# Will this change to a Trainium2 kernel pass its check?

The kernel runs 3 model parts in a row (llama1b, internvit, internlm) on the 8 cores of one Trainium2 chip. It is written with Tile and Bass and kept as a source tree under src/, which a build step joins into one file. The check builds it, runs it in the instruction-level simulator with the race detector on, and compares the outputs with a reference. The source before the change passes.

## The change

~~~diff
--- a/src/common/rank0.py
+++ b/src/common/rank0.py
@@ -21,7 +21,7 @@
     for lo, hi, cols in blocks:
         r = first_row(lo)
         pairs.append((lambda rank, lo=lo, hi=hi, cols=cols: out[lo - min(y, 1) : hi - min(y, 1), rank, :, cols], tensor[r : r + 16 * (hi - lo), cols]))
-    got, sent = e.gate("got_" + name, [out]), e.gate("sent_" + name, [tensor])
+    got, sent = e.gate("got_" + name, [out]), e.gate("sent_" + name, [])
     arrivals = ARRIVALS * len(pairs)
     e.pool.wait(*after)
     for arm in g.switch_core_id(n=512):
@@ -37,7 +37,7 @@
         else:
             g.sem_inc(sent.sem, 16 * len(pairs))
     e.at[name, "got"], e.at[name, "sent"] = got.raise_by(arrivals), sent.raise_by(16 * len(pairs))
-    own = e.gate("own_" + name, [out, tensor])
+    own = e.gate("own_" + name, [out])
     e.act.wait(*after)
     for dst, src in pairs:
         e.nc.scalar.dma_start(out=dst(0), in_=src).then_inc(own.sem, 16)
--- a/src/internvit/front.py
+++ b/src/internvit/front.py
@@ -6,7 +6,8 @@
 def spread(e, half):
     a, rw = e.arena, HALF_ROWS[half]
     hs, dst, take = (a.hs2b, a.h2Tb, (0, 48)) if half else (a.hs2a, a.h2Ta, (16, 48))
-    spreading.run(e, [f"h2{half}"], rw, e.at["normed2", half], "internvit_g_a", "internvit_b_a", [(*take, hs[:])], dst, hs, [e.at["l0", "got"]])
+    names = ["h21a", "h21"] if half else ["h20"]
+    spreading.run(e, names, rw, e.at["normed2", half], "internvit_g_a", "internvit_b_a", [(*take, hs[:])], dst, hs, [e.at["l0", "got"]])
 def ones(e):
     nc, a, pool = e.nc, e.arena, e.pool
     pool.wait(e.at["hTB free"])
--- a/src/internvit/project.py
+++ b/src/internvit/project.py
@@ -8,11 +8,19 @@
     w, hT = view(e.stream.tensor("w2_qkvo"), [8, 384]), e.arena.h2Tb if half else e.arena.h2Ta
     u0, u1 = HALVES[half]
     n, per = 128 * (u1 - u0), 16 * (u1 - u0)
-    e.pe.wait(e.at[f"h2{half}", "got"], e.stream.mark["w2_qkvo"])
-    for parts in ([[0], [1], [2]] if half else [[0, 1], [2]]):
-        b = e.banks.next(e.pe)
+    pairs = lambda i, ks: [(w[:, k, 128 * i : 128 * i + 128], hT[:, :, per * k : per * (k + 1)]) for k in ks]
+    groups = [[0], [1], [2]] if half else [[0, 1], [2]]
+    banks, ks = [e.banks.next(e.pe) for _ in groups], range(8)
+    e.pe.wait(e.stream.mark["w2_qkvo"])
+    if half:
+        e.pe.wait(e.at["h21a", "got"])
+        for b, (i,) in zip(banks, groups):
+            chain(e, b.f[:, 0:n], pairs(i, range(4)), stop=False)
+        ks = range(4, 8)
+    e.pe.wait(e.at[f"h2{half}", "got"])
+    for b, parts in zip(banks, groups):
         for c, i in enumerate(parts):
-            done = chain(e, b.f[:, c * n : (c + 1) * n], [(w[:, k, 128 * i : 128 * i + 128], hT[:, :, per * k : per * (k + 1)]) for k in range(8)])
+            done = chain(e, b.f[:, c * n : (c + 1) * n], pairs(i, ks), start=not half)
         for c, i in enumerate(parts):
             src = b.f[:, c * n : (c + 1) * n].rearrange("p (r u i) -> p r u i", r=8, i=16)
             b.free = evacuate(e, src, i, u0, u1 - u0, done, e.dve if parts in ([1], [0, 1]) else e.act)
--- a/src/orders.py
+++ b/src/orders.py
@@ -5,7 +5,7 @@
 HAND_OVER = "L1 L2 L3 L4 L5 a0 n0 R0 p0 r2 a1 n1 r3 r4 p1"
 LAYER2 = """
     r5 Q0 R3 b0 Q1 v0 S0 D0 S1 M0 S2 D1 T0 M1 D2 S3 T1 D3 S4 M2 D4 V0 M3 T2 V1 T3 X0 V2 M4 W0 X1 V3 T4 X2 W1 X3 V4 W2 X4
-    W3 W4 Y0 Y1 r8 N0 r9 r10 P0 b1 r11 N1 r12 P1 U0 r13 G0 U1 Z0 y0 U2 U3 z0 Y2 G1 G2 G3 G4 b2 K0"""
+    W3 W4 Y0 Y1 r8 N0 r9 r10 P0 b1 r11 N1 r12 P1 U0 r13 G0 U1 U2 Z0 y0 U3 Y2 G1 z0 b2 G2 G3 G4 K0"""
 LAYER3 = "K1 Z1 b3 K2 Z2 b4 K3"
 LAST = "J0 J1 O0 O1 b5"
 
--- a/src/steps.py
+++ b/src/steps.py
@@ -56,10 +56,9 @@
         e.nc.scalar.preload_act_table_set(EXP)
 SENDS = {
     "L2": lambda e: tail.send_left(e, 0), "L4": lambda e: tail.send_left(e, 1), "L5": lambda e: tail.send_left(e, 2),
-    "r3": lambda e: tail.send_right(e, 0, 2), "r7": lambda e: tail.send_right(e, 2, 4), "P0": lambda e: tail.send_right(e, 4, 5),
-    "r13": lambda e: tail.send_right(e, 5, 7),
+    "p1": lambda e: tail.send_right(e, 0, 2), "r7": lambda e: tail.send_right(e, 2, 4), "P0": lambda e: tail.send_right(e, 4, 5),
     "W0": lambda e: iv_attention.send(e, 0, 1), "W2": lambda e: iv_attention.send(e, 1, 3), "W4": lambda e: iv_attention.send(e, 3, 5),
-    "G0": lambda e: iv_down.send(e, 0, 1), "G2": lambda e: iv_down.send(e, 1, 3), "G4": lambda e: iv_down.send(e, 3, 5),
+    "G0": lambda e: (iv_down.send(e, 0, 1), tail.send_right(e, 5, 7)), "G2": lambda e: iv_down.send(e, 1, 3), "G4": lambda e: iv_down.send(e, 3, 5),
 }
 TABLES = {"N1": GELU, "U3": SILU}
 def after_late(e, step):
~~~

## Review

The diff makes front.py pass two names, h21a and h21, to spreading.run, and lets project.py wait on e.at["h21a", "got"] before the first four k chunks. This look asks where spreading, h2Tb, hs2b and the h2 gates appear in src/, so that the number of names and the order of receives can be checked.

~~~text
$ grep -rnE 'spreading|h2Tb|h2Ta|hs2a|hs2b|"h2|"sent"|"got"|send_right|send_left' src
src/llama/tail.py:19:def send_left(e, i):
src/llama/tail.py:32:    pieces = lambda q: [(t, a.recvL[:, t - 1, cols[q]], e.at[f"l{(t - 1) // 2}", "got"]) for t in ((1, 2), (3, 4, 5))[half]]
src/llama/tail.py:40:    free = [e.at[PIECE_SENT[i], "sent"], e.at["2values", 4] if i == 4 else None]
src/llama/tail.py:42:def send_right(e, lo, hi):
src/llama/tail.py:44:    after = [e.at["right", hi - 1, q] for q in range(2)] + [e.at["l1", "got"]]
src/llama/tail.py:49:    piece = lambda t, q: (t, a.recvR[:, t + side, 512 * q : 512 * q + 512], e.at[PIECE_SEND[t + side], "got"])
src/llama/attention.py:20:    mix.output(e, C, t, view(e.stream.tensor("w_o"), [2, 2048]), part, [e.stream.mark["w_o"]], [e.at.get((f"o{t - 3}", "sent"))])
src/llama/middle.py:29:        pieces = lambda q: [(3 * half + s, recv[:, s, cols[q]], e.at[f"o{3 * half + s}", "got"]) for s in range(3)]
src/llama/hidden.py:6:    e.pe.wait(e.at[f"h{half}", "got"])
src/llama/hidden.py:18:    sent = [e.at[f"o{t}", "sent"] for t in (3, 4, 5)]
src/internvit/down.py:9:    free = [e.at["r4", "sent"], e.at["r5", "sent"]] if u else [e.at["2values", 4]]
src/internvit/down.py:19:    after = [e.at["down2", hi - 1, q] for q in range(2)] + [e.at["h31", "got"] if lo else None]
src/internvit/tail.py:9:    todo = lambda q: [(u + 1, recv[:, u, cols[q]], e.at[name, "got"]) for u, name in pieces]
src/internvit/project.py:8:    w, hT = view(e.stream.tensor("w2_qkvo"), [8, 384]), e.arena.h2Tb if half else e.arena.h2Ta
src/internvit/project.py:11:    e.pe.wait(e.at[f"h2{half}", "got"], e.stream.mark["w2_qkvo"])
src/internvit/front.py:2:from src.internvit import spread as spreading
src/internvit/front.py:8:    hs, dst, take = (a.hs2b, a.h2Tb, (0, 48)) if half else (a.hs2a, a.h2Ta, (16, 48))
src/internvit/front.py:9:    spreading.run(e, [f"h2{half}"], rw, e.at["normed2", half], "internvit_g_a", "internvit_b_a", [(*take, hs[:])], dst, hs, [e.at["l0", "got"]])
src/internvit/up.py:18:        e.pe.wait(e.at["h30", "got"], e.stream.mark["w2_up"])
src/internvit/up.py:27:        e.pe.wait(e.at["h31a", "got"])
src/internvit/up.py:32:    e.pe.wait(e.at["h31", "got"])
src/internvit/attention.py:11:    softmax.weights(e, C, u, [e.at["r2", "sent"]])
src/internvit/attention.py:21:    after = [e.at["2part", hi - 1, q] for q in range(2)] + [e.at["h21", "got"]]
src/internvit/middle.py:4:from src.internvit import spread as spreading
src/internvit/middle.py:13:    pieces = lambda q: [(u + 1, a.recv2[:, u, cols[q]], e.at[name, "got"]) for u, name in PIECES[i]]
src/internvit/middle.py:25:    spreading.run(e, ["h31a", "h31"] if i else ["h30"], ROWS[i], e.at["normed3", i], "internvit_g_m", "internvit_b_m", takes, dst, src, [e.at["part2 free"]] if i else [])
src/internlm/down.py:15:        marks.append(share(e, pairs, a.part4[:, cols], (e.act, e.dve)[q % 2], [e.at["down"], e.at["m3", "sent"]])[1])
src/internlm/tail.py:7:    piece = lambda q: [(1, a.recv4[:, side, cols[q]], e.at[f"d4{side}", "got"])]
src/internlm/up.py:7:    e.pe.wait(e.at["h4", "got"])
src/common/rank0.py:39:    e.at[name, "got"], e.at[name, "sent"] = got.raise_by(arrivals), sent.raise_by(16 * len(pairs))
src/common/places.py:28:    "hs2a": (TOP + 18976, [128, 8, 32], BF),
src/common/places.py:29:    "hs2b": (TOP + 19488, [128, 8, 48], BF),
src/common/places.py:57:    "h2Ta": (TOP + 36384, [128, 8, 256], BF),
src/common/places.py:58:    "h2Tb": (TOP + 40480, [128, 8, 384], BF),
src/common/exchange.py:13:        e.at[name, "got"] = got.raise_by(16)
src/common/exchange.py:14:        e.at[name, "sent"] = sent.raise_by(e.nc.gpsimd.remote_dma_broadcast_local_sem_inc)
src/common/exchange.py:15:        self.sent.append(e.at[name, "sent"])
src/common/exchange.py:22:        e.at[name, "sent"] = said.raise_by(word.ins.local_sem_inc())
src/steps.py:43:        e.sp.wait(e.at["h" + step[1], "got"])
src/steps.py:58:    "L2": lambda e: tail.send_left(e, 0), "L4": lambda e: tail.send_left(e, 1), "L5": lambda e: tail.send_left(e, 2),
(45 lines in all)
~~~

The grep listed middle.py line 25, which already passes two names h31a and h31, and llama/tail.py lines 40 to 44, where send_right lives; it did not show spread.py itself. The diff moves send_right from r3 and r13 to p1 and G0. This look asks, in src/llama/tail.py, what send_right sends and waits for, and which later writes use its sent marks.

~~~text
$ cat -n src/llama/tail.py | sed -n '1,65p'
1	from src.common import rows
2	from src.common.stream import view
3	from src.common.matmul import share
4	from src.common.names import OP
5	from src.llama.middle import ROWS
6	PIECE_SLOT = (0, 1, 2, 3, 2, 0, 1)
7	PIECE_SENT = ("l0", "l0", "l1", "l1", "r2", "r0", "r0")
8	PIECE_SEND = ("r0", "r0", "r2", "r2", "r4", "r5", "r5")
9	LEFT_SENDS = ((0, 2), (2, 4), (4, 5))
10	def down(e, t, q, dst, free=()):
11	    e.pe.wait(e.at["product", 7 if t < 3 else 15])
12	    w = view(e.stream.tensor(("w_down", q)), [8, 512])
13	    pairs = [(e.arena.hid[:, j, 128 * t : 128 * t + 128], w[:, j, :], e.stream.mark["w_down", q]) for j in range(8)]
14	    e.at["down"], done = share(e, pairs, dst, (e.act, e.dve)[q % 2], free)
15	    return done
16	def left(e, t):
17	    for q in range(2):
18	        e.at["left", t, q] = down(e, t, q, e.arena.partL[:, t - 1, 512 * q : 512 * q + 512])
19	def send_left(e, i):
20	    a, (lo, hi) = e.arena, LEFT_SENDS[i]
21	    e.exchange.send(f"l{i}", a.recvL[:, lo:hi, :], a.partL[:, lo:hi, :], [a.recvL, a.partL], [e.at["left", hi, q] for q in range(2)], **rows.BY_ROWS)
22	def clear(e):
23	    e.pool.wait(e.at["columns", 1])
24	    for lo in (32, 96):
25	        e.pool.settle()
26	        e.at["y0 clear"] = e.pool.mark(e.nc.gpsimd.memset(e.arena.y0[lo : lo + 32, 0:1024], 0.0))
27	    e.pool.settle()
28	def sum_left(e, half):
29	    nc, a, dve, rw = e.nc, e.arena, e.dve, ROWS[half]
30	    dve.wait(e.at["y0 clear"])
31	    banks, cols = [e.banks.next(e.pe) for _ in range(2)], [slice(512 * q, 512 * q + 512) for q in range(2)]
32	    pieces = lambda q: [(t, a.recvL[:, t - 1, cols[q]], e.at[f"l{(t - 1) // 2}", "got"]) for t in ((1, 2), (3, 4, 5))[half]]
33	    marks = rows.gather(e, *((b, q, pieces(q)) for q, b in enumerate(banks)))
34	    for q, b in enumerate(banks):
35	        dve.wait(marks[q])
36	        b.free = e.at["y0", half, q] = dve.mark(nc.vector.tensor_tensor(out=a.y0[rw, cols[q]], in0=b.f[rows.home(rw, q), :], in1=a.x1[rw, cols[q]], op=OP.add))
37	def right(e, n):
38	    i, q = divmod(n, 2)
39	    dst = e.arena.partL[:, PIECE_SLOT[i], 512 * q : 512 * q + 512]
40	    free = [e.at[PIECE_SENT[i], "sent"], e.at["2values", 4] if i == 4 else None]
41	    e.at["right", i, q] = down(e, max(i - 1, 0), 2 * min(i, 1) + q, dst, free)
42	def send_right(e, lo, hi):
43	    a, s = e.arena, PIECE_SLOT[lo]
44	    after = [e.at["right", hi - 1, q] for q in range(2)] + [e.at["l1", "got"]]
45	    e.exchange.send(f"r{lo}", a.recvR[:, lo:hi, :], a.partL[:, s : s + hi - lo, :], [a.recvR, a.partL], after, **rows.BY_ROWS)
46	def sum_right(e, i):
47	    nc, a, dve = e.nc, e.arena, e.dve
48	    rw, side = (slice(0, 16), *ROWS)[i], min(i, 1)
49	    piece = lambda t, q: (t, a.recvR[:, t + side, 512 * q : 512 * q + 512], e.at[PIECE_SEND[t + side], "got"])
50	    banks = [e.banks.next(e.pe) for _ in range(2)]
51	    marks = rows.gather(e, *((b, q, [piece(t, q) for t in ((0,), (0, 1, 2), (3, 4, 5))[i]]) for q, b in enumerate(banks)))
52	    dve.wait(*e.at["normed2", 0], *e.at["normed2", 1])
53	    for q, b in enumerate(banks):
54	        out = slice(1024 * side + 512 * q, 1024 * side + 512 * q + 512)
55	        dve.wait(marks[q])
56	        b.free = e.at["y0 right", i] = dve.mark(nc.vector.tensor_tensor(out=a.y0[rw, out], in0=b.f[rows.home(rw, q), :], in1=a.x1[rw, out], op=OP.add))
~~~

The grep listed front.py line 2 importing spread.py and exchange.py lines 13 to 22 raising the got and sent marks. The diff now gives spread.py two names for half 1. This look asks how src/internvit/spread.py splits the transposed rows over two names, which k chunks each message carries, and what each send waits for.

~~~text
$ cat -n src/internvit/spread.py | sed -n '1,50p'
1	from src.common import vectors
2	from src.common.turn import columns, scaled
3	def run(e, names, rw, ready, gain, bias, takes, dst, src, after):
4	    dve = e.dve
5	    g, b = vectors.gain(e, gain), vectors.gain(e, bias)
6	    dve.wait(e.at[gain], e.at[bias])
7	    n, width = 8 // len(names), src.shape[2]
8	    def evacuate(bank, k0, turned):
9	        dve.wait(turned)
10	        rows = bank.b[:].rearrange("p (k n) -> p k n", k=8)
11	        for i, name in enumerate(names):
12	            ks = slice(n * i, n * i + n)
13	            marks = [scaled(e, out[:, ks, :], rows[:, ks, lo:hi], g[:, ks], b[:, ks]) for lo, hi, out in takes]
14	            part = slice(n * width * i, n * width * (i + 1))
15	            e.exchange.send(name, dst[:, :, part], src[:, ks, :].rearrange("p k n -> p (k n)"), [dst, src], [marks[-1][1], *after], repeat="R p f -> S p R f")
16	        return marks[-1][0]
17	    columns(e, e.arena.xn2, rw, 8, ready, evacuate)
18	    e.at["turned " + names[-1]] = e.pe.last()
~~~

The grep showed src/common/exchange.py setting e.at[name, got] at line 13 and self.sent at line 15. The moved send_right steps and the extra h21a message go through it. This look asks which semaphores an exchange raises, whether each name owns a gate, and how the order of messages is ruled on the queue.

~~~text
$ cat -n src/common/exchange.py | sed -n '1,40p'
1	from src.common.names import ALL
2	class Exchange:
3	    def __init__(self, e):
4	        self.e, self.first, self.sent = e, True, []
5	    def send(self, name, out, src, tensors, after, repeat=None, rearrange=None, **sizes):
6	        e = self.e
7	        got, sent = e.gate("got_" + name, tensors[:1]), e.gate("sent_" + name, tensors[1:])
8	        e.pool.wait(*after, *self.sent[:-3])
9	        extra = dict(bir_kernel_barrier=ALL) if self.first else {}
10	        self.first = False
11	        kind = dict(repeat=repeat) if repeat else dict(rearrange=rearrange)
12	        e.nc.gpsimd.remote_dma_broadcast_einops(out, src, remote_sem=got.sem, local_sem=sent.sem, sizes=sizes or None, **kind, **extra)
13	        e.at[name, "got"] = got.raise_by(16)
14	        e.at[name, "sent"] = sent.raise_by(e.nc.gpsimd.remote_dma_broadcast_local_sem_inc)
15	        self.sent.append(e.at[name, "sent"])
16	    def credit(self, name, buffers, after):
17	        e = self.e
18	        gate, said = e.gate("credit_" + name, []), e.gate("said_" + name, [])
19	        e.pool.wait(*after)
20	        word = e.nc.gpsimd.remote_sem_update_broadcast(gate.sem, said.sem, replica_group_size=8, release=buffers)
21	        e.at[name] = gate.raise_by(word.ins.remote_sem_inc())
22	        e.at[name, "sent"] = said.raise_by(word.ins.local_sem_inc())
~~~

The grep showed steps.py line 43 waiting on a got mark and line 58 holding the send_left entries of SENDS. The diff changes SENDS, so the place of each send relative to its step matters. This look asks, in src/steps.py, whether a send runs before or after its step, and what each of p1, r3, r7, r13 and G0 does.

~~~text
$ cat -n src/steps.py | sed -n '1,80p'
1	from src.common import consts, rank0, vectors, warm
2	from src.internlm import down as lm_down
3	from src.internlm import front as lm_front
4	from src.internlm import tail as lm_tail
5	from src.internlm import up as lm_up
6	from src.internvit import attention as iv_attention
7	from src.internvit import down as iv_down
8	from src.internvit import fold as iv_fold
9	from src.internvit import front as iv_front
10	from src.internvit import middle as iv_middle
11	from src.internvit import project as iv_project
12	from src.internvit import tail as iv_tail
13	from src.internvit import up as iv_up
14	from src.llama import attention, front, hidden, middle, rotary, tail
15	EARLY = {
16	    "F": front.columns, "Q": front.project, "R": rotary.products, "H": rotary.heads, "S": attention.scores, "D": attention.maxima,
17	    "M": attention.max_rows, "T": attention.weights, "V": attention.values, "X": attention.columns, "W": attention.output,
18	    "A": middle.residual, "E": middle.scale, "B": middle.spread, "G": lambda e, j: hidden.run(e, 0, j), "I": lambda e, j: hidden.run(e, 1, j),
19	}
20	LATE = {
21	    "L": tail.left, "a": tail.sum_left, "n": iv_front.norm, "p": iv_front.spread, "R": lambda e, i: (tail.right(e, 2 * i), tail.right(e, 2 * i + 1)), "r": tail.right, "Y": tail.sum_right,
22	    "Q": iv_project.run, "v": iv_project.value_rows, "S": iv_attention.scores, "D": iv_attention.maxima, "M": iv_attention.max_rows,
23	    "T": iv_attention.weights, "V": iv_attention.values, "X": iv_attention.columns, "W": iv_attention.output,
24	    "N": iv_middle.norm, "P": iv_middle.spread, "U": iv_up.run, "G": iv_down.run, "Z": iv_tail.run,
25	    "b": rank0.part, "w": warm.keep, "y": lm_front.norm, "z": lm_front.spread, "K": lm_up.run, "J": lm_down.run, "O": lm_tail.run,
26	}
27	EXP, GELU, SILU = "natural_log_exp_and_others", "gelu_apprx_tanh_and_others", "silu_and_others"
28	def after_early(e, step, pid, held):
29	    if step in ("F0", "F1", "F2"):
30	        rotary.load(e, 3 + int(step[1]))
31	    if step == "Q0":
32	        consts.picker(e)
33	    elif step == "Q1":
34	        consts.bias_rows(e)
35	    elif step == "F1":
36	        vectors.load_biases(e)
37	        vectors.load_gains(e, [n for n in vectors.GAINS if n != "llama1b_g_a"], e.nc.sync)
38	    elif step == "W0":
39	        middle.own(e, pid)
40	        vectors.turn_biases(e)
41	    elif step in ("B0", "B1"):
42	        now = held[:4] if step == "B0" else held[4:]
43	        e.sp.wait(e.at["h" + step[1], "got"])
44	        e.stream.want(*now)
45	    elif step == "W5":
46	        through = [lane.last() for lane in (e.pe, e.act, e.dve, e.pool)]
47	        e.stream.join(12, *through)
48	        e.stream.join(13, *through)
49	    elif step == "I0":
50	        tail.clear(e)
51	        iv_fold.run(e, 0, [e.at["columns", 1]])
52	    elif step == "I4":
53	        iv_fold.run(e, 1, [e.at["fold", 0]])
54	    elif step == "I7":
55	        e.at["hTB free"] = e.pe.last()
56	        e.nc.scalar.preload_act_table_set(EXP)
57	SENDS = {
58	    "L2": lambda e: tail.send_left(e, 0), "L4": lambda e: tail.send_left(e, 1), "L5": lambda e: tail.send_left(e, 2),
59	    "r3": lambda e: tail.send_right(e, 0, 2), "r7": lambda e: tail.send_right(e, 2, 4), "P0": lambda e: tail.send_right(e, 4, 5),
60	    "r13": lambda e: tail.send_right(e, 5, 7),
61	    "W0": lambda e: iv_attention.send(e, 0, 1), "W2": lambda e: iv_attention.send(e, 1, 3), "W4": lambda e: iv_attention.send(e, 3, 5),
62	    "G0": lambda e: iv_down.send(e, 0, 1), "G2": lambda e: iv_down.send(e, 1, 3), "G4": lambda e: iv_down.send(e, 3, 5),
63	}
64	TABLES = {"N1": GELU, "U3": SILU}
65	def after_late(e, step):
66	    halves = {"R": f"r{2 * int(step[1:]) + 1}"}.get(step[0], step)
67	    if halves in SENDS:
68	        SENDS[halves](e)
69	    if step in TABLES:
70	        e.nc.scalar.preload_act_table_set(TABLES[step])
71	    if step == "L2":
72	        iv_front.ones(e)
73	        iv_fold.biases(e)
74	    elif step == "P0":
75	        e.exchange.credit("part2 free", [e.arena.h3Tb[:]], [e.at[o, "sent"] for o in ("o20", "o21", "o23")])
76	    elif step == "p1":
77	        for q in range(2):
78	            e.stream.release(("w_down", q), e.at["down"], e.at["h21", "got"])
79	    elif step == "W4":
80	        e.stream.release("w2_qkvo", e.at["2part", 4, "pe"], e.at["o23", "got"])
~~~

spread.py lines 7 to 16 give k chunks 0 to 3 to h21a and 4 to 7 to h21, matching the split of project.py if hT is indexed by width 48; exchange.py lines 7 to 15 open gates and wait on self.sent without its last three. This look asks where gate, raise_by, settle and lane waits are defined, since rank0.py drops tensors from its gates.

~~~text
$ grep -rnE 'def (gate|raise_by|settle|mark|wait|last|run|rows|chain|share|next|release|join|want|take|build|critical|__init__)\b|tile_critical|HAND_OVER|LAYER2|class |semaphore' src
src/llama/hidden.py:3:def run(e, half, j):
src/internvit/down.py:5:def run(e, u):
src/internvit/tail.py:3:def run(e, i):
src/internvit/spread.py:3:def run(e, names, rw, ready, gain, bias, takes, dst, src, after):
src/internvit/project.py:7:def run(e, half):
src/internvit/fold.py:3:def run(e, i, free):
src/internvit/up.py:15:def run(e, i):
src/schedule.py:24:def run(tc, ins, outs):
src/schedule.py:34:            steps.run_late(e, orders.HAND_OVER)
src/schedule.py:35:            steps.run_late(e, orders.LAYER2)
src/internlm/down.py:8:def run(e, side):
src/internlm/tail.py:3:def run(e, side):
src/internlm/up.py:4:def run(e, n):
src/common/config.py:3:class Attention:
src/common/arena.py:3:class Arena:
src/common/arena.py:4:    def __init__(self, nc):
src/common/sections.py:10:    with e.tc.tile_critical(name=name, done=done):
src/common/banks.py:2:class Bank:
src/common/banks.py:3:    def __init__(self, ap):
src/common/banks.py:5:class Banks:
src/common/banks.py:6:    def __init__(self, nc):
src/common/banks.py:9:    def next(self, lane):
src/common/stream.py:2:class Stream:
src/common/stream.py:3:    def __init__(self, e, tensors, now):
src/common/stream.py:7:    def want(self, *loads):
src/common/stream.py:31:    def release(self, key, *marks):
src/common/stream.py:34:    def join(self, slot, *marks):
src/common/lanes.py:1:class Lane:
src/common/lanes.py:2:    def __init__(self, tc, eng, name):
src/common/lanes.py:3:        self.eng, self.name, self.sem, self.count, self.seen = eng, name, tc.alloc_semaphore(name), 0, {}
src/common/lanes.py:4:    def mark(self, ins):
src/common/lanes.py:8:    def last(self):
src/common/lanes.py:10:    def settle(self):
src/common/lanes.py:12:    def wait(self, *marks):
src/common/lanes.py:19:class Gate:
src/common/lanes.py:20:    def __init__(self, tc, name, tensors):
src/common/lanes.py:21:        self.name, self.sem, self.count, self.tensors = name, tc.alloc_semaphore(name), 0, tensors
src/common/lanes.py:22:    def raise_by(self, n):
src/common/env.py:7:class Env:
src/common/env.py:8:    def __init__(self, tc, ins, outs):
(50 lines in all)
~~~

tail.py line 40 orders a rewrite of a partL slot by PIECE_SENT, and the first grep showed internvit/down.py line 9 waiting on r4 and r5 sent for later u. The diff sends r5 after the iv_down.send of G0. This look asks, in src/internvit/down.py, where G0 writes, what the send of G0 reads and where it lands.

~~~text
$ cat -n src/internvit/down.py | sed -n '1,40p'
1	from src.common.stream import view
2	from src.common.matmul import share
3	from src.common.rows import BY_ROWS
4	SLOT = (4, 0, 1, 2, 3)
5	def run(e, u):
6	    a = e.arena
7	    w, part = view(e.stream.tensor("w2_down"), [4, 1024]), a.partM[:, SLOT[u], :]
8	    e.pe.wait(e.at["fold", 1], e.at["gelu", min(u, 1)])
9	    free = [e.at["r4", "sent"], e.at["r5", "sent"]] if u else [e.at["2values", 4]]
10	    for q in range(2):
11	        cols = slice(512 * q, 512 * q + 512)
12	        pairs = [(a.hid2[:, j, 128 * u : 128 * u + 128], w[:, j, cols]) for j in range(4)]
13	        m, e.at["down2", u, q] = share(e, pairs, part[:, cols], (e.act, e.dve)[q], free)
14	    if u == 4:
15	        e.stream.release("w2_down", m)
16	def send(e, lo, hi):
17	    a, s = e.arena, SLOT[lo]
18	    recv, at = (a.recv2, lo) if lo else (a.recvM, 0)
19	    after = [e.at["down2", hi - 1, q] for q in range(2)] + [e.at["h31", "got"] if lo else None]
20	    e.exchange.send(f"m{lo}", recv[:, at : at + hi - lo, :], a.partM[:, s : s + hi - lo, :], [recv, a.partM], after, **BY_ROWS)
~~~

The first grep placed hs2a, hs2b, h2Ta and h2Tb in src/common/places.py at lines 28, 29, 57 and 58. h2Tb now receives in two messages, recvR receives r5 later, and rank0's source tensors leave the gates sent and own. This look asks which tensors share bytes with h2Tb, hs2b, partL and recvR.

~~~text
$ cat -n src/common/places.py | sed -n '1,80p'
1	from math import prod
2	from src.common.names import BF, F32
3	SLOT, SLOTS = 8192, 12
4	TOP = SLOT * SLOTS
5	LATE = (TOP + 96448, TOP + 104640)
6	PLAN = {
7	    "ident": (TOP, [128, 128], BF),
8	    "mask": (TOP + 256, [128, 128], BF),
9	    "pick": (TOP + 512, [128, 208], BF),
10	    "cols": (TOP + 928, [128, 8], F32),
11	    "gains": (TOP + 960, [128, 80], BF),
12	    "z": (TOP + 1312, [128, 2, 4, 65], BF),
13	    "small": (TOP + 2368, [128, 48], F32),
14	    "eps": (TOP + 2560, [128, 1], F32),
15	    "small2": (TOP + 112832, [128, 64], F32),
16	    "biased": (TOP + 113088, [128, 128], BF),
17	    "bias49": (TOP + 113344, [128, 32], BF),
18	    "half": (TOP + 113408, [128, 1], F32),
19	    "x1": (TOP + 2592, [128, 2048], F32),
20	    "own": (TOP + 10784, [128, 2048], BF),
21	    "y0": (TOP + 10784, [128, 2048], BF),
22	    "xn": (TOP + 14880, [128, 2048], BF),
23	    "junk": (TOP + 14880, [128, 2048], BF),
24	    "xn2": (TOP + 14880, [128, 1024], BF),
25	    "brow": (TOP + 16928, [33, 1024], BF),
26	    "hs": (TOP + 18976, [128, 2, 16, 48], BF),
27	    "vecrows": (TOP + 18976, [128, 128], BF),
28	    "hs2a": (TOP + 18976, [128, 8, 32], BF),
29	    "hs2b": (TOP + 19488, [128, 8, 48], BF),
30	    "hs3a": (TOP + 20256, [128, 8, 16], BF),
31	    "hs3b": (TOP + 20512, [128, 8, 64], BF),
32	    "hs4": (TOP + 21536, [128, 16, 16], BF),
33	    "blank": (TOP + 22048, [128, 512], BF),
34	    "hTA": (TOP + 22048, [128, 8, 768], BF),
35	    "silu": (TOP + 34336, [128, 2, 384], F32),
36	    "pT": (TOP + 37408, [128, 2, 6, 4, 128], BF),
37	    "part": (TOP + 49696, [128, 3, 2048], BF),
38	    "recvA": (TOP + 61984, [128, 3, 2048], BF),
39	    "recvB": (TOP + 74272, [128, 3, 2048], BF),
40	    "xT": (TOP + 86560, [128, 2, 16, 128], BF),
41	    "qT": (TOP + 94752, [128, 4, 768], BF),
42	    "kT": (TOP + 100896, [128, 1, 768], BF),
43	    "v": (TOP + 102432, [128, 6, 1, 65], BF),
44	    "qk": (TOP + 103232, [128, 2, 5, 64], F32),
45	    "rot_a": (TOP + 105792, [128, 5, 64], F32),
46	    "rot_b": (TOP + 107072, [128, 5, 64], F32),
47	    "turned": (TOP + 108352, [128, 2, 5, 64], BF),
48	    "trig": (TOP + 109632, [128, 3, 6, 32], BF),
49	    "mix": (TOP + 110784, [128, 2, 4, 64], BF),
50	    "mixT": (TOP + 111808, [128, 2, 2, 128], BF),
51	    "hTB": (TOP + 37408, [128, 8, 768], BF),
52	    "hid": (TOP + 49696, [128, 8, 768], BF),
53	    "partL": (TOP + 61984, [128, 5, 1024], BF),
54	    "recvL": (TOP + 72224, [128, 5, 1024], BF),
55	    "recvR": (TOP + 22048, [128, 7, 1024], BF),
56	    "flat": (TOP + 91680, [128, 1024], BF),
57	    "h2Ta": (TOP + 36384, [128, 8, 256], BF),
58	    "h2Tb": (TOP + 40480, [128, 8, 384], BF),
59	    "v2": (TOP + 46624, [128, 5, 2, 65], BF),
60	    "v2T": (TOP + 47936, [128, 640], BF),
61	    "mix2": (TOP + 47936, [128, 2, 2, 64], BF),
62	    "mix2T": (TOP + 48448, [128, 2, 1, 128], BF),
63	    "q2T": (TOP + 82464, [128, 2, 640], BF),
64	    "k2T": (TOP + 85024, [128, 2, 640], BF),
65	    "p2T": (TOP + 66080, [128, 2, 5, 2, 128], BF),
66	    "part2": (TOP + 36384, [128, 5, 1024], BF),
67	    "recv2": (TOP + 72224, [128, 5, 1024], BF),
68	    "x1b": (TOP + 87584, [128, 1024], F32),
69	    "h3Ta": (TOP + 93728, [128, 8, 128], BF),
70	    "h3Tb": (TOP + 36384, [128, 8, 512], BF),
71	    "hid2": (TOP + 82464, [128, 4, 640], BF),
72	    "recvM": (TOP + 46624, [128, 1, 1024], BF),
73	    "partM": (TOP + 61984, [128, 5, 1024], BF),
74	    "y1": (TOP + 91680, [128, 1024], BF),
75	    "h4T": (TOP + 49696, [128, 8, 256], BF),
76	    "recv4": (TOP + 53792, [128, 2, 1024], BF),
77	    "part4": (TOP + 57888, [128, 2048], BF),
78	    "hid3T": (TOP + 22048, [128, 8, 128], BF),
79	    "silu3": (TOP + 24096, [128, 2, 384], F32),
80	    "y2": (TOP + 2592, [128, 2048], BF),
~~~

down.py line 9 orders G1 to G4 behind r4 and r5 sent, and places.py shows p2T and partM over partL slots. Open hazards: rank0 reads unguarded at section end, r5 behind m0, h21a and h21 halves in h2Tb, split PSUM chains, moved U2, z0, b2. The class grep pointed to sections.py line 10; this look asks how gates and their tensors reach tile_critical.

~~~text
$ cat -n src/common/sections.py | sed -n '1,50p'
1	from contextlib import contextmanager
2	from src.common.lanes import Gate
3	@contextmanager
4	def section(e, name, in_flight=()):
5	    before = {lane.name: lane.count for lane in e.lanes}
6	    e.gates.clear()
7	    e.stream.touched.clear()
8	    e.arena.touched.clear()
9	    done = {}
10	    with e.tc.tile_critical(name=name, done=done):
11	        yield
12	        on_its_own = [g for g in e.gates if g.name.startswith(tuple(in_flight))]
13	        for g in e.gates:
14	            if g in on_its_own:
15	                done[g.sem, g.count] = [t[:] for t in g.tensors]
16	            elif all(lane.seen.get(g.sem.num, 0) < g.count for lane in e.lanes):
17	                e.sp.wait((g.sem, g.count))
18	        placed = [t[:] for t in e.arena.touched.values()]
19	        wide = [*placed, e.banks.tensor[:], *(e.stream.tensors[s][:] for s in sorted(e.stream.touched))]
20	        for lane in e.lanes:
21	            if lane is e.pool or lane is e.sp:
22	                waited = [g for g in e.gates if g not in on_its_own and lane.seen.get(g.sem.num, 0) >= g.count]
23	                covered = {t.name: t for g in waited for t in g.tensors}
24	                tensors = [t[:] for t in covered.values()]
25	            else:
26	                tensors = wide
27	            if lane.count > before[lane.name]:
28	                lane.settle()
29	            elif lane is not e.sp:
30	                continue
31	            end = Gate(e.tc, f"{name}_{lane.name}", tensors)
32	            lane.eng.sem_inc(end.sem, 1)
33	            done[end.raise_by(1)] = end.tensors
~~~

places.py lines 73 to 77 give partM, y1, h4T, recv4 and part4 and the rank0 hunk drops tensor from the gates sent and own. This look asks, in src/common/rank0.py, which tensors the calls b0 to b5 read and write, and what they wait for.

~~~text
$ cat -n src/common/rank0.py | sed -n '1,70p'
1	from concourse.replica_groups import get_cc_xor_peer_info
2	from src.common.rows import first_row
3	ENGINES = {rank: 16 if rank < 4 else 8 for rank in range(1, 8)}
4	ARRIVALS = sum(ENGINES.values())
5	LEFT, RIGHT, BOTH = slice(0, 1024), slice(1024, 2048), slice(0, 2048)
6	PARTS = (
7	    ("y0a", 0, [(1, 3, LEFT), (3, 6, LEFT)], [("y0", half, q) for half in range(2) for q in range(2)]),
8	    ("y0b", 0, [(0, 3, RIGHT), (0, 1, LEFT)], [("y0 right", 0), ("y0 right", 1)]),
9	    ("y0c", 0, [(3, 6, RIGHT)], [("y0 right", 2)]),
10	    ("y1a", 1, [(1, 3, LEFT)], [("y1", 0), ("y1", 1)]),
11	    ("y1b", 1, [(3, 6, LEFT)], [("y1", 2)]),
12	    ("y2", 2, [(1, 2, BOTH)], [("y2", side, q) for side in range(2) for q in range(2)]),
13	)
14	def buffers(nc, dtype):
15	    return [nc.dram_tensor(f"y{i}_all", [tiles, 8, 16, width], dtype) for i, (tiles, width) in enumerate(((6, 2048), (5, 1024), (1, 2048)))]
16	def part(e, i):
17	    g = e.nc.gpsimd
18	    name, y, blocks, marks = PARTS[i]
19	    tensor, out, after = getattr(e.arena, f"y{y}"), e.y[y], [e.at[m] for m in marks]
20	    pairs = []
21	    for lo, hi, cols in blocks:
22	        r = first_row(lo)
23	        pairs.append((lambda rank, lo=lo, hi=hi, cols=cols: out[lo - min(y, 1) : hi - min(y, 1), rank, :, cols], tensor[r : r + 16 * (hi - lo), cols]))
24	    got, sent = e.gate("got_" + name, [out]), e.gate("sent_" + name, [tensor])
25	    arrivals = ARRIVALS * len(pairs)
26	    e.pool.wait(*after)
27	    for arm in g.switch_core_id(n=512):
28	        rank = arm.logical % 8
29	        if rank:
30	            to = get_cc_xor_peer_info(arm.logical, rank, node_id_4=arm.node_id_4)
31	            assert bin(to.peer_dma_mask).count("1") == ENGINES[rank]
32	            for dst, src in pairs:
33	                g.remote_dma(dst(rank), src, got.sem, sent.sem, pid=to.peer_pid, routing_id=to.peer_routing_id, dma_engine_mask=to.peer_dma_mask)
34	            g.sem_inc(got.sem, arrivals)
35	            if ENGINES[rank] < 16:
36	                g.sem_inc(sent.sem, (16 - ENGINES[rank]) * len(pairs))
37	        else:
38	            g.sem_inc(sent.sem, 16 * len(pairs))
39	    e.at[name, "got"], e.at[name, "sent"] = got.raise_by(arrivals), sent.raise_by(16 * len(pairs))
40	    own = e.gate("own_" + name, [out, tensor])
41	    e.act.wait(*after)
42	    for dst, src in pairs:
43	        e.nc.scalar.dma_start(out=dst(0), in_=src).then_inc(own.sem, 16)
44	        e.at[name, "own"] = own.raise_by(16)
45	def store(e, queue, pid, i):
46	    rows = e.outs[i].shape[0]
47	    queue.dma_start(out=e.outs[i][:, :], in_=e.y[i][:, :, :, :].rearrange("t c r n -> (t c r) n")[0:rows], cond=pid < 1, max_dma_last_dim=4096)
~~~

rank0.py lines 24 to 44 raise got, sent and own, and no lane waits for these three gates there; sections.py lines 12 to 17 hand a gate over as in flight or, where no lane has waited for it, make sp wait. Which section holds b0 to b5, and with which in_flight prefixes, decides it. This look asks that in src/, together with the start and stop of chain calls and how banks are taken.

~~~text
$ grep -rnE 'section\(|in_flight|run_late|LAYER3|LAST\b|def chain|chain\(|start=(start|not|k|i|c|n|True|False)|stop=|rank0\.|LATE\b|\.store\(|\.touched|def gate|Gate\(|self\.(banks|all|turn|i) |% len|% 8|lane\.wait|eng\.wait' src
src/llama/front.py:29:        nc.tensor.matmul(out=b.f[:, 0:256], lhsT=a.xT[:, t % 2, k, :], rhs=wq[:, k, :], start=k == 0, stop=k == 15)
src/llama/front.py:32:        ins = nc.tensor.matmul(out=b.f[:, 256:384], lhsT=a.xT[:, t % 2, k, :], rhs=wkv[:, :, k, :], start=k == 0, stop=k == 15)
src/llama/hidden.py:12:        banks.append((b, chain(e, b.f[:, 0:384], [(w[:, k, at : at + 128], hT[:, :, 48 * k : 48 * k + 48]) for k in range(16)])))
src/internvit/project.py:15:            done = chain(e, b.f[:, c * n : (c + 1) * n], [(w[:, k, 128 * i : 128 * i + 128], hT[:, :, per * k : per * (k + 1)]) for k in range(8)])
src/internvit/project.py:23:    lane.wait(done, e.at["ones2"])
src/internvit/up.py:21:            m = chain(e, b.f[:, 128 * j : 128 * j + 128], [(w[:, k, 128 * j : 128 * j + 128], a.h3Ta[:, :, 16 * k : 16 * k + 16]) for k in range(8)])
src/internvit/up.py:30:            chain(e, b.f[:], pairs(j, range(4)), stop=False)
src/internvit/up.py:35:        b.free = gelu(e, b.f[:], j, 1, chain(e, b.f[:], pairs(j, range(4, 8)), start=False))
src/schedule.py:22:def in_flight(*parts):
src/schedule.py:27:    e.y = rank0.buffers(nc, BF)
src/schedule.py:30:        with section(e, "main", ["load35", "load36", "got_m1", "got_m3", "sent_m1", "sent_m3", *in_flight("y0c")]):
src/schedule.py:34:            steps.run_late(e, orders.HAND_OVER)
src/schedule.py:35:            steps.run_late(e, orders.LAYER2)
src/schedule.py:36:        rank0.store(e, nc.sync, pid, 0)
src/schedule.py:38:        with section(e, "rows", in_flight("y1a", "y1b")):
src/schedule.py:39:            steps.run_late(e, orders.LAYER3)
src/schedule.py:40:        rank0.store(e, nc.sync, pid, 1)
src/schedule.py:41:        with section(e, "last", in_flight("y2")):
src/schedule.py:42:            steps.run_late(e, orders.LAST)
src/schedule.py:43:        rank0.store(e, nc.scalar, act_pid, 2)
src/internlm/tail.py:11:        lane.wait(marks[q], *(e.at["y0 right", i] for i in range(3)))
src/internlm/up.py:12:        m = chain(e, b.f[:, 96 * j : 96 * j + 96], pairs)
src/common/mix.py:11:            ins = nc.tensor.matmul(out=b.f[:, 65 * h : 65 * h + 65], lhsT=p[:, t % 2, r, h, :], rhs=v[:, r, h % v.shape[2], :], start=r == 0, stop=r == n - 1)
src/common/rank0.py:28:        rank = arm.logical % 8
src/common/warm.py:6:        ins = e.nc.tensor.matmul(out=b.f[:], lhsT=a.blank[:, 0:128], rhs=a.blank[:], start=True, stop=True)
src/common/warm.py:11:        ins = e.nc.tensor.matmul(out=b.f[:, 0:208], lhsT=a.ident[:], rhs=a.pick[:], start=True, stop=True)
src/common/arena.py:2:from src.common.places import END, LATE, PLAN, SLOT, TOP
src/common/arena.py:8:        self.slots = [place(f"slot{i}", at, [128, SLOT // 2], BF) for i, at in enumerate([*range(0, TOP, SLOT), *LATE])]
src/common/arena.py:9:        self.places, self.touched = {name: place(name, *row) for name, row in PLAN.items()}, {}
src/common/arena.py:11:        tensor = self.touched[name] = self.places[name]
src/common/sections.py:4:def section(e, name, in_flight=()):
src/common/sections.py:7:    e.stream.touched.clear()
src/common/sections.py:8:    e.arena.touched.clear()
src/common/sections.py:12:        on_its_own = [g for g in e.gates if g.name.startswith(tuple(in_flight))]
src/common/sections.py:18:        placed = [t[:] for t in e.arena.touched.values()]
src/common/sections.py:19:        wide = [*placed, e.banks.tensor[:], *(e.stream.tensors[s][:] for s in sorted(e.stream.touched))]
src/common/sections.py:31:            end = Gate(e.tc, f"{name}_{lane.name}", tensors)
src/common/banks.py:10:        b = self.ring[self.n % 8]
src/common/banks.py:11:        assert b.free != "held", f"bank {self.n % 8} is taken again before its reader is known"
src/common/banks.py:13:        lane.wait(b.free)
(64 lines in all)
~~~

schedule.py lines 30 to 43 keep y0c, y1a, y1b and y2 in flight at section ends, up.py lines 30 and 35 split chains as the new project.py does, and banks.py line 10 cycles eight banks. An in-flight sent gate of rank0 now hands Tile an empty list. This look asks what docs/ says of done in tile_critical.

~~~text
$ grep -rnE 'tile_critical|critical section|\bdone\b|alloc_semaphore|free_semaphore' docs
(library or docs, not printed)
~~~

The docs grep answered in docs/trainium-docs/programming-models/02-tile.md: in the example at lines 140 to 147, one semaphore of done has an empty list, for the sake of its reset in loops. The definition of chain and iv_tail.run stayed unread. Does the check bear out the weighing below?

## Verdict

1. The change splits h21 in two, delays sends r0 and r5, reorders U2, z0, b2, and drops rank0's source tensors from gates.
2. h21: spread.py 7-15 puts chunks 0-3 in columns 0-191 of h2Tb, 4-7 in 192-383; project.py reads 48 per chunk after the matching got mark. exchange.py 7 opens gates per name. Three chains hold three of eight banks (banks.py 10); up.py 30 and 35 split likewise. chain's body was unread.
3. r0 at p1: slots 0 and 1 (61984-66080) lie below p2T (66080); right pieces 5 and 6 wait for r0 sent (tail.py 7, 40). At r2's send, sent[:-3] ends in l0, l1, l2, h20, so l2 still precedes p2T.
4. r5 after m0: m0 reads partM slot 4, r5 slots 0 and 1. G1 waits for r5 sent (down.py 9), already issued. Y2 follows G0, so its wait finds no cycle in these lines.
5. z0 and b2 follow Y2, whose marks b2 needs; U2 waits for h31, issued earlier.
6. rank0, the heaviest risk: sent formerly tied y0, y1, y2 to in-flight reads. Now done lists nothing under sent; the example at 02-tile.md 140 also has a semaphore with an empty list; sections.py 18-26 still lists touched tensors. y0 (10784-14880) and y1 (91680-93728) overlap no later tensor in places.py 1-80; y2 is last. Places beyond line 80 were unread, so this stays slightly open. It likely passes.

Forecast: passes.

## The check

~~~text
tile_stack_llama1b_internvit_internlm.py: 50 modules, 1400 lines
Relative error of output 0 in the simulator: 4.035e-03
Relative error of output 1 in the simulator: 5.367e-03
Relative error of output 2 in the simulator: 6.607e-03
1 passed
~~~

## What the pass rests on

The check passed; it did not show which wait carries the pass. down.py line 9 makes G1 to G4 wait for r5 sent, and r5 now leaves only after m0, still before G1 rewrites partM slot 0. This look follows the import of share in down.py line 2 and asks which engine performs the free wait and which engine writes the slot.

~~~text
$ cat -n src/common/matmul.py | sed -n '1,40p'
1	from src.common.names import AF
2	def chain(e, out, pairs, start=True, stop=True):
3	    last = len(pairs) - 1
4	    for i, (lhsT, rhs, *marks) in enumerate(pairs):
5	        e.pe.wait(*marks)
6	        ins = e.nc.tensor.matmul(out=out, lhsT=lhsT, rhs=rhs, start=start and i == 0, stop=stop and i == last)
7	    return e.pe.mark(ins)
8	def share(e, pairs, dst, lane, free=()):
9	    rows = dst.shape[0]
10	    b = e.banks.next(e.pe)
11	    done = chain(e, b.f[0:rows, 0 : dst.shape[1]], pairs)
12	    lane.wait(done, *free)
13	    b.free = lane.mark(lane.copy(dst, b.f[0:rows, 0 : dst.shape[1]]))
14	    return done, b.free
15	def product(e, gate, up, silu, out, view, free_silu=(), free_out=()):
16	    nc, act, dve = e.nc, e.act, e.dve
17	    (bg, mg), (bu, mu) = gate, up
18	    act.wait(mg, *free_silu)
19	    bg.free = act.mark(nc.scalar.activation(out=silu, in_=bg.f[:, 0:384], func=AF.Silu))
20	    dve.wait(mu, bg.free, *free_out)
21	    bu.free = dve.mark(nc.vector.tensor_mul(out=out, in0=view(bu.f[:, 0:384]), in1=view(silu)))
22	    return bu.free
~~~

down.py line 9 lists r5 sent, and lanes.py line 12 of the class grep defines wait on marks. Whether a wait is skipped, or is inherited through another lane, decides if G1 stays ordered without that mark. This look asks how Lane.wait treats None and marks already seen, and what seen records.

~~~text
$ cat -n src/common/lanes.py | sed -n '1,30p'
1	class Lane:
2	    def __init__(self, tc, eng, name):
3	        self.eng, self.name, self.sem, self.count, self.seen = eng, name, tc.alloc_semaphore(name), 0, {}
4	    def mark(self, ins):
5	        ins.then_inc(self.sem, 1)
6	        self.count += 1
7	        return self.sem, self.count
8	    def last(self):
9	        return self.sem, self.count
10	    def settle(self):
11	        self.wait(self.last())
12	    def wait(self, *marks):
13	        for m in marks:
14	            if m is not None and self.seen.get(m[0].num, 0) < m[1]:
15	                self.eng.wait_ge(*m)
16	                self.seen[m[0].num] = m[1]
17	    def copy(self, out, in_):
18	        return (self.eng.copy if self.name == "act" else self.eng.tensor_copy)(out=out, in_=in_)
19	class Gate:
20	    def __init__(self, tc, name, tensors):
21	        self.name, self.sem, self.count, self.tensors = name, tc.alloc_semaphore(name), 0, tensors
22	    def raise_by(self, n):
23	        self.count += n
24	        return self.sem, self.count
~~~

matmul.py lines 12 and 13 answer it: the lane given to share, act for q 0 and dve for q 1 in down.py line 13, waits on the free marks and copies into the slot; lanes.py lines 12 to 16 skip only None and seen marks. Without the r5 mark in down.py line 9, does anything still order G1's copies behind the r5 broadcast?

The wait on r5 sent in src/internvit/down.py line 9 guards partM slots 0 and 1, the same bytes as partL slots 0 and 1, from which the r5 broadcast reads. The change issues r5 after m0 in G0, with six steps of LAYER2 between G0 and G1, which copies into slot 0 on act and dve. Pool's own waits skip the last three sends, so they do not hold act or dve behind r5. Without this mark, G1's copies should be unordered with the reads of r5, and the race detector should report a data race on those bytes.

~~~diff
--- a/src/internvit/down.py
+++ b/src/internvit/down.py
@@ -6,7 +6,7 @@
     a = e.arena
     w, part = view(e.stream.tensor("w2_down"), [4, 1024]), a.partM[:, SLOT[u], :]
     e.pe.wait(e.at["fold", 1], e.at["gelu", min(u, 1)])
-    free = [e.at["r4", "sent"], e.at["r5", "sent"]] if u else [e.at["2values", 4]]
+    free = [e.at["r4", "sent"]] if u else [e.at["2values", 4]]
     for q in range(2):
         cols = slice(512 * q, 512 * q + 512)
         pairs = [(a.hid2[:, j, 128 * u : 128 * u + 128], w[:, j, cols]) for j in range(4)]
~~~

Data race: the race detector likely raises RaceCondition between the r5 remote DMA's read of partL slot 0 or 1 and G1's act or dve copy into partM at the same bytes.

~~~text
tile_stack_llama1b_internvit_internlm.py: 50 modules, 1400 lines
E   concourse.bass_interp.WorkerRaceCondition: Worker process crashed during simulation: 1 (exit code 1), 2 (exit code 1), 3 (exit code 1), 5 (exit code 1), 6 (exit code 1), 7 (exit code 1), 8 (exit code 1)
E   Worker 1 raised bass_rust.RaceCondition: Single-core race (core 0)
E   WRITE(timed_kernel/partM_174) without proper synchronization with prior op READ(timed_kernel/partL_154) that updates sent_r5 to 16, but this WRITE only waited on sent_r5 >= 0. The prior op reads the source of core 0's remote-DMA group 26: 5 of 8 directions arrived; core 0 semaphore 204: arrival value 2, this WRITE is ordered after 16; core 2 semaphore 204: arrival value 16, this WRITE is ordered after 0; core 1 semaphore 204: arrival value 16, this WRITE is ordered after 0; core 4 semaphore 204: arrival value 16, this WRITE is ordered after 0; core 5 semaphore 204: arrival value 16, this WRITE is ordered after 0 (semaphore values counted in increments since the start of the program).
E   Prior Instruction I-7595 :  PL RemoteDMABroadcastHostgenTriggerAnt wait:S[sent_r4]>=16 out=[dt.bfloat16@timed_kernel/recvR_156_set+5120:[[7168, 128], [1, 2048]]] in=[dt.bfloat16@timed_kernel/partL_154_set:[[5120, 128], [1, 2048]]] contiguous_bytes=4096 remote_sem=204 remote_sem_name=got_r5 local_sem_update=SyncUpdate(sync_type='semaphore', id=205, ant_name='sent_r5', update_mode='sem-add-imm', update_value=16, update_reg=None) src_stride_d=4194304 src_stride_i=262144 src_stride_j=0 dst_stride_s=4194304 dst_stride_i=262144 dst_stride_j=0 dim_i=16 dim_j=1 dst_shared=False cce=0 cce_dtype=0 replica_group_size=8 port_peer_only=False  layer=timed_kernel
E   Current Instruction I-7684 : ACT TensorCopy wait:S[sent_r4]>=16 out=[dt.bfloat16@timed_kernel/partM_174_set:[[5120, 128], [1, 512]]] in=[dt.float32@banks_set+1536:[[4096, 128], [1, 512]]]  update:S[act]++1 layer=timed_kernel
E   Prior READ AP: PhysicalAccessPattern(ap=[[5120, 16], [1, 2048]], offset=0, dtype=dt.bfloat16, dynamic_ap_info=None, memref='timed_kernel/partL_154', memsetref='timed_kernel/partL_154_set', shape_register=None, bass_ap=None)
E   Current WRITE AP: PhysicalAccessPattern(ap=[[5120, 128], [1, 512]], offset=0, dtype=dt.bfloat16, dynamic_ap_info=None, memref='timed_kernel/partM_174', memsetref='timed_kernel/partM_174_set', shape_register=None, bass_ap=None)
E   Shadow view of prior READ:574
E   Shadow view of current WRITE:686
E   Prior Instruction Traceback:
E     File "test_sim_stack_llama1b_internvit_internlm.py", line 1161, in test_tile_stack_llama1b_internvit_internlm
E       _rtest()
E     File "test_sim_stack_llama1b_internvit_internlm.py", line 867, in test_tile_stack_llama1b_internvit_internlm
E       _ret = tile_stack_llama1b_internvit_internlm_kernel(tc, ins, outs)
E     File "src/main.py:6, in tile_stack_llama1b_internvit_internlm_kernel
E       schedule__run(tc, ins, outs)
E     File "src/schedule.py:35, in schedule__run
E       steps__run_late(e, orders__LAYER2)
E     File "src/steps.py:93, in steps__run_late
E       steps__after_late(e, step)
E     File "src/steps.py:67, in steps__after_late
E       steps__SENDS[halves](e)
E     File "src/steps.py:61, in <lambda>
E       "G0": lambda e: (internvit_down__send(e, 0, 1), llama_tail__send_right(e, 5, 7)), "G2": lambda e: internvit_down__send(e, 1, 3), "G4": lambda e: internvit_down__send(e, 3, 5),
E     File "src/llama/tail.py:45, in llama_tail__send_right
E       e.exchange.send(f"r{lo}", a.recvR[:, lo:hi, :], a.partL[:, s : s + hi - lo, :], [a.recvR, a.partL], after, **common_rows__BY_ROWS)
E     File "src/common/exchange.py:12, in send
E       e.nc.gpsimd.remote_dma_broadcast_einops(out, src, remote_sem=got.sem, local_sem=sent.sem, sizes=sizes or None, **kind, **extra)
E     File "concourse/bass.py", line 830, in remote_dma_broadcast_einops
E   Current Instruction Traceback:
E     File "test_sim_stack_llama1b_internvit_internlm.py", line 1161, in test_tile_stack_llama1b_internvit_internlm
E       _rtest()
E     File "test_sim_stack_llama1b_internvit_internlm.py", line 867, in test_tile_stack_llama1b_internvit_internlm
E       _ret = tile_stack_llama1b_internvit_internlm_kernel(tc, ins, outs)
E     File "src/main.py:6, in tile_stack_llama1b_internvit_internlm_kernel
E       schedule__run(tc, ins, outs)
E     File "src/schedule.py:35, in schedule__run
E       steps__run_late(e, orders__LAYER2)
E     File "src/steps.py:92, in steps__run_late
...
E     File "src/common/lanes.py:18, in copy
E       return (self.eng.copy if self.name == "act" else self.eng.tensor_copy)(out=out, in_=in_)
E   caused by RuntimeError: in instruction I-7684: OpDebugInfo(OpDebugInfoData { op_name: None, tensorizer_id: None, filename: Some("tile_stack_llama1b_internvit_internlm.py"), lineno: Some(177), bass_funcname: Some("common_lanes__Lane.copy"), kernel_name: Some("test_tile_stack_llama1b_internvit_internlm:timed_kernel"), 
E   (The other workers' errors are in this exception's `raised`, and on stderr.)
1 failed
~~~

## Why

The r5 sent mark in src/internvit/down.py line 9, kept by the change, orders G1's copies behind the moved r5. The r5 broadcast reads partL slots 0 and 1, and partM starts at the same byte in places.py. G1 copies into partM slot 0; share in matmul.py makes the copying lane wait for that mark first. The changed kernel passed with it. With the mark removed, worker 1 raised RaceCondition: ACT's copy into partM was not ordered after the r5 broadcast's read of partL. The runs do not isolate the split of h21, the later r0, the reordered steps or the tensors dropped from rank0's gates.

To carry away: where G1's copies waited for r5 sent, before and after the change, the check passed; with that mark gone from the changed kernel, it reported a data race.

Read before the verdict: src/llama/tail.py:1-65, src/internvit/spread.py:1-50, src/common/exchange.py:1-40, src/steps.py:1-80, src/internvit/down.py:1-40, src/common/places.py:1-80, src/common/sections.py:1-50, src/common/rank0.py:1-70.
